# Will this change to a Trainium2 kernel pass its check?

The kernel runs 3 model parts in a row (olmo, olmoed, whisper) on the 8 cores of one Trainium2 chip. It is written with Tile and Bass and kept as a source tree under src/, which a build step joins into one file. The check builds it, runs it in the instruction-level simulator with the race detector on, and compares the outputs with a reference. The source before the change passes.

## The change

~~~diff
--- a/src/common/plan.py
+++ b/src/common/plan.py
@@ -24,7 +24,7 @@
 y_rows 256 olmo.join olmoed.join 2
 own_cols 512 olmo.mlp olmoed.sums
 th 2048 olmo.mlp olmoed.experts
-hid_rows 1024 olmo.mlp olmoed.experts 2
+hid_rows 1024 olmo.mlp olmoed.experts 3
 box0 4096 all.first all.last
 box1 4096 all.first all.last
 box2 4096 all.first all.last
--- a/src/schedule.py
+++ b/src/schedule.py
@@ -77,17 +77,17 @@
         k.stream.forget("olmo_o")
         k.stream.run(1)
     with k.stage("olmo", "mlp"):
-        rows = [m0.first_block(i) for i in range(2)]
-        own = [own_rows(k, "x1_own0", m0.x1T)]
+        rows = [m0.first_block(0)]
+        m1 = mlp.Mlp(k, c1, join.join(k, c1, xT[1]))
+        k.filler.add("mlp1 block", m1.block(0))
+        k.filler.finish("mlp1 block")
+        rows.append(m0.first_block(1))
+        own = [own_rows(k, f"x1_own{m.ch.tb}", m.x1T) for m in (m0, m1)]
         for i in range(2):
             m0.flip(i, rows[i])
         with k.stage("olmoed", "enter"):
             small["olmoed"]["g_a_rows"] = k.sb("g_a_rows", [P, 256], BF)
             spread_rows(k, small["olmoed"]["g_a_rows"][:], small["olmoed"]["g_a"][:])
-        m1 = mlp.Mlp(k, c1, join.join(k, c1, xT[1]))
-        k.filler.add("mlp1 block", m1.block(0))
-        k.filler.finish("mlp1 block")
-        own.append(own_rows(k, "x1_own1", m1.x1T))
         k.stream.run(3)
         m0.first_down()
         k.filler.add("mlp1", m1.rest())
~~~

## Review

The change gives hid_rows a third slot and moves the join for m1 ahead of m0.first_block(1) and the flips. How does schedule.py order the stages up to the olmo mlp stage before the change?

~~~text
$ cat -n src/schedule.py | sed -n '1,80p'
1	from contextlib import ExitStack
2	import concourse.bass as bass
3	from concourse import mybir
4	from src.common import attention, plan as plan_all, qkv
5	from src.common.kernel import Kernel
6	from src.common.owners import own_rows, spread_rows
7	from src.common.proj import project_out
8	from src.common.rope import make_tables
9	from src.common.slots import cut
10	from src.common.types import BF, Chain, P
11	from src.olmo import enter, finish, join, mlp, plan as olmo_plan
12	from src.olmo.config import CFG as OLMO
13	from src.olmoed import enter as e_enter, experts, finish as e_finish, join as e_join, plan as olmoed_plan
14	from src.olmoed.config import CFG as OLMOED
15	from src.whisper import enter as w_enter, heads, mlp as w_mlp, plan as whisper_plan, residual
16	from src.whisper.config import CFG as WHISPER
17	from src.whisper.crossattn import cross_attention
18	from src.whisper.memory import Memory
19	from src.whisper.selfattn import self_attention
20	from src.whisper.vectors import Vectors
21	PLANS = {"all": plan_all.BUFFERS, "olmo": olmo_plan.BUFFERS, "olmoed": olmoed_plan.BUFFERS, "whisper": whisper_plan.BUFFERS}
22	ORDERED = {mybir.EngineType.PE, mybir.EngineType.Activation, mybir.EngineType.DVE, mybir.EngineType.Pool, mybir.EngineType.SP}
23	ROWS = "R (j i) c -> S (R i) (j c)"
24	def small_loads(k, small, vec):
25	    olmoed_plan.load_vectors(k, OLMOED, small["olmoed"])
26	    vec.load()
27	def olmo(k, small, vec):
28	    c0, c1 = Chain(OLMO, 0), Chain(OLMO, 1)
29	    k.stream.run(7)
30	    small_loads(k, small, vec)
31	    k.sp_pid()
32	    w = {n: cut(k.stream.get(f"olmo_{n}"), 16, 256) for n in "qkv"}
33	    with k.stage("olmo", "qkv"):
34	        k.warm(3000)
35	        xT = [enter.flip_prompt(k, small["olmo"]["x"][0], 0)]
36	        tables = make_tables(k, OLMO, small["olmo"]["gain"], small["olmo"]["turn"])
37	        h0 = lambda kt: xT[0][:, kt]
38	        h1 = lambda kt: xT[1][:, kt]
39	        stat = [k.sb(f"qk_stat{tb}", [P, 2]) for tb in range(2)]
40	        rows = k.sb("k_rows", [P, 2 * P])
41	        k.warm(2000)
42	        tq = qkv.turned(k, c0, 0, qkv.project(k, h0, w["q"]), stat[0], tables)
43	        k.warm(1500)
44	        tk = qkv.turned(k, c0, 1, qkv.project(k, h0, w["k"]), stat[0], tables)
45	        qkv.send_stat(k, c0, stat[0])
46	        xT.append(enter.flip_prompt(k, small["olmo"]["x"][1], 1))
47	        q1 = qkv.project(k, h1, w["q"])
48	        qT, kT = zip(attention.flip_both(k, c0, tq, tk))
49	        k1 = qkv.project(k, h1, w["k"])
50	    with k.stage("olmo", "qkv1"):
51	        tq, tk = qkv.turned(k, c1, 0, q1, stat[1], tables), qkv.turned(k, c1, 1, k1, stat[1], tables)
52	        qkv.send_stat(k, c1, stat[1])
53	        v = [qkv.values(k, c0, h0, w["v"])]
54	        k.warm(1500)
55	    with k.stage("olmo", "attend"):
56	        attention.mix(k, c0, attention.exponentials(k, c0, qT[0], kT, rows), v)
57	        w["o"] = cut(k.stream.get("olmo_o"), 16, 256)
58	    with k.stage("olmo", "attend1"):
59	        q1T, k1T = attention.flip_both(k, c1, tq, tk)
60	        v.append(qkv.values(k, c1, h1, w["v"]))
61	        exps = attention.exponentials(k, c1, q1T, [kT[0], k1T], rows)
62	        k.stream.forget("olmo_q", "olmo_k", "olmo_v")
63	    with k.stage("olmo", "proj"):
64	        k.warm(1000)
65	        join.send_output(k, c0, project_out(k, c0, w["o"]), small["olmo"]["g_a2"])
66	        k.stream.run(1, after=k.exchange.arrival["mixes0"])
67	    with k.stage("olmo", "attend1"):
68	        attention.mix(k, c1, exps, v)
69	    with k.stage("olmo", "join"):
70	        k.warm(1500)
71	        gain = k.sb("g_m2_rows", [P, 256], BF)
72	        spread_rows(k, gain[:], small["olmo"]["g_m2"][:])
73	        m0 = mlp.Mlp(k, c0, join.join(k, c0, xT[0]))
74	        k.stream.run(13, after=k.exchange.arrival["y_sums0"])
75	    with k.stage("olmo", "proj1"):
76	        join.send_output(k, c1, project_out(k, c1, w["o"]), small["olmo"]["g_a2"])
77	        k.stream.forget("olmo_o")
78	        k.stream.run(1)
79	    with k.stage("olmo", "mlp"):
80	        rows = [m0.first_block(i) for i in range(2)]
~~~

The plan table in the diff gives th one slot of 2048 bytes and hid_rows two slots before the change. What do first_block, flip, block, rest and first_down do in src/olmo/mlp.py, and which tiles do they allocate?

~~~text
$ cat -n src/olmo/mlp.py | sed -n '1,80p'
1	from src.common.gated import flip_hidden, gated, partial_sums, send_piece
2	from src.common.slots import cut
3	from src.common.types import BF, P
4	class Mlp:
5	    def __init__(self, k, ch, x1T):
6	        self.k, self.ch, self.x1T = k, ch, x1T
7	        with k.stage("olmo", "mlp"):
8	            self.hid = k.sb(f"hid{ch.tb}", [P, 8, P], BF)
9	    def slots(self, which, i):
10	        return [self.k.stream.get(f"olmo_{which}{i}{h}") for h in range(2)]
11	    def new_parts(self):
12	        with self.k.stage("olmo", "down"):
13	            return [self.k.sb(f"part{self.ch.tb}", [P, 512], BF) for _ in range(4)]
14	    def flip(self, i, rows):
15	        flip_hidden(self.k, self.hid[:, 4 * i : 4 * i + 4], rows)
16	    def send(self, n, part):
17	        send_piece(self.k, f"parts{self.ch.tb}", part, n)
18	    def first_block(self, i):
19	        return self.k.pipeline.gated(self.x1T, self.slots("gate", i), self.slots("up", i), 0.5)
20	    def first_down(self):
21	        self.k.pipeline.partial_sums(self.new_parts(), self.hid, [self.k.stream.get(f"olmo_down{u}") for u in range(4)], self.send)
22	    def block(self, i):
23	        k = self.k
24	        def weight(which):
25	            w = [cut(s, 8, 512) for s in self.slots(which, i)]
26	            return lambda kt: w[kt // 8][:, kt % 8]
27	        rows = yield from gated(k, lambda kt: self.x1T[kt // 4][:, kt % 4], weight("gate"), weight("up"), 0.5)
28	        k.stream.forget(*(f"olmo_{w}{i}{h}" for w in ("gate", "up") for h in range(2)))
29	        yield 300
30	        self.flip(i, rows)
31	        yield 300
32	    def down(self):
33	        k = self.k
34	        self.parts = self.new_parts()
35	        w = [cut(k.stream.get(f"olmo_down{u}"), 2, 2048) for u in range(4)]
36	        yield from partial_sums(k, self.parts, self.hid, lambda kt: w[kt // 2][:, kt % 2], 8)
37	        k.stream.forget(*(f"olmo_down{u}" for u in range(4)))
38	    def rest(self):
39	        for part in (self.block(1), self.down()):
40	            yield from part
41	    def send_all(self):
42	        for n, part in enumerate(self.parts):
43	            self.send(n, part)
~~~

The schedule lines of the diff print join.join(k, c1, xT[1]) as what feeds m1. Which tiles does src/olmo/join.py use in join and send_output?

~~~text
$ cat -n src/olmo/join.py | sed -n '1,70p'
1	from src.common.norms import inverse_root, token_rows
2	from src.common.proj import send_token_sums
3	from src.common.types import ACT, ALU, AX, BF, P
4	def send_output(k, ch, y, gain):
5	    nc = k.nc
6	    sq, yg = k.sb(f"y_sq{ch.tb}", [P, 2, P], BF), k.sb(f"y_own{ch.tb}", [P, 2, P], BF)
7	    for b in range(2):
8	        nc.vector.tensor_scalar(yg[:, b], y[:, b], gain[:, b : b + 1], None, ALU.mult)
9	    k.exchange.gather(f"ys{ch.tb}", yg[:].rearrange("p b t -> p (b t)"), "R p c -> S p R c")
10	    nc.scalar.activation(sq[:], y, ACT.Square)
11	    send_token_sums(k, ch, sq)
12	def join(k, ch, xT):
13	    nc = k.nc
14	    sums = k.exchange.receive(f"y_sums{ch.tb}")
15	    total, rows = k.sb("y_total", [P, 1]), k.sb("y_rows", [P, P], BF)
16	    nc.vector.tensor_reduce(total[:], sums.rearrange("p r c -> p c r"), axis=AX, op=ALU.add)
17	    token_rows(k, rows[:], inverse_root(k, "y", total[:], 1, 2048, ch.cfg.eps)[:])
18	    ys = k.exchange.receive(f"ys{ch.tb}").rearrange("p r (b t) -> p (r b) t", b=2)
19	    x1T = []
20	    for q in range(4):
21	        at, scaled = slice(4 * q, 4 * q + 4), k.sb("scaled", [P, 4, P], BF)
22	        x1T.append(k.sb(f"x1T{ch.tb}", [P, 4, P], BF))
23	        nc.vector.tensor_tensor(scaled[:], ys[:, at], rows[:].unsqueeze(1).to_broadcast([P, 4, P]), ALU.mult)
24	        nc.vector.tensor_tensor(x1T[q][:], scaled[:], xT[:, at], ALU.add)
25	    return x1T
~~~

The plan names stages and slots in columns, and the printed lines have not shown the code that turns them into offsets. Which files define the stage, sb, filler and slot handling, and who uses hid_rows?

~~~text
$ grep -rnE 'hid_rows|def (stage|sb|finish|add|run|own_rows|ps|psum|warm|forget)\b|BUFFERS|class ' src
src/olmoed/config.py:1:class CFG:
src/olmoed/plan.py:4:BUFFERS = """
src/olmoed/finish.py:3:def finish(k, x1):
src/whisper/config.py:1:class CFG:
src/whisper/plan.py:6:BUFFERS = """
src/whisper/vectors.py:8:class Vectors:
src/whisper/memory.py:5:class Memory:
src/schedule.py:21:PLANS = {"all": plan_all.BUFFERS, "olmo": olmo_plan.BUFFERS, "olmoed": olmoed_plan.BUFFERS, "whisper": whisper_plan.BUFFERS}
src/schedule.py:197:def run(tc, ins, outs):
src/common/owners.py:9:def own_rows(k, tag, xT):
src/common/filler.py:2:class Filler:
src/common/filler.py:5:    def add(self, name, steps):
src/common/filler.py:18:    def finish(self, name):
src/common/arena.py:6:class Buffer:
src/common/arena.py:28:class Arena:
src/common/banks.py:9:class Banks:
src/common/gated.py:14:    th, hid = k.sb("th", [P, 512]), k.sb("hid_rows", [P, 512], BF)
src/common/stream.py:6:class Stream:
src/common/stream.py:12:    def add(self, name, parts):
src/common/stream.py:16:    def run(self, slots, after=None):
src/common/stream.py:39:    def forget(self, *names):
src/common/consts.py:2:class Consts:
src/common/plan.py:1:BUFFERS = """
src/common/plan.py:27:hid_rows 1024 olmo.mlp olmoed.experts 2
src/common/exchange.py:3:class Exchange:
src/common/types.py:11:class Chain:
src/common/pipeline.py:4:class Pipeline:
src/common/pipeline.py:24:        th, hid = k.sb("th", [P, 512]), k.sb("hid_rows", [P, 512], BF)
src/common/kernel.py:11:class Kernel:
src/common/kernel.py:31:    def stage(self, layer, name):
src/common/kernel.py:36:    def sb(self, tag, shape, dtype=F32):
src/common/kernel.py:38:    def ps(self, tag, shape, dtype=F32):
src/common/kernel.py:44:    def warm(self, ns):
src/build.py:43:class Module:
src/build.py:112:            self.edit(n.lineno, line.index(n.name.encode(), line.index(b"class " if isinstance(n, ast.ClassDef) else b"def ", n.col_offset) + 4), n.name, self.prefix + n.name)
src/olmo/config.py:1:class CFG:
src/olmo/mlp.py:4:class Mlp:
src/olmo/plan.py:4:BUFFERS = """
src/olmo/finish.py:4:def finish(k, ch, x1, gain):
~~~

The listing put hid_rows in src/common/gated.py line 14, src/common/pipeline.py line 24 and plan.py line 27. How does src/common/arena.py place a buffer and its slots?

~~~text
$ cat -n src/common/arena.py | sed -n '1,80p'
1	from src.common.types import BF
2	from src.stages import STAGES
3	GRAIN = 32
4	def up(n):
5	    return (n + GRAIN - 1) // GRAIN * GRAIN
6	class Buffer:
7	    def __init__(self, layer, tag, size, first, last, copies):
8	        self.key, self.size, self.copies = (layer, tag), up(size), copies
9	        self.first, self.last, self.at = STAGES.index(first), STAGES.index(last), None
10	        assert self.first <= self.last, self.key
11	    def meets(self, other):
12	        return self.first <= other.last and other.first <= self.last
13	def read_plan(layer, text):
14	    for line in text.strip().split("\n"):
15	        tag, size, first, last, *more = line.split()
16	        first, last = (s if "." in s else f"{layer}.{s}" for s in (first, last))
17	        yield Buffer(layer, tag, int(size), first, last, int(more[0]) if more else 1)
18	def place(buffers):
19	    placed = []
20	    for b in sorted(buffers, key=lambda b: (-b.size * b.copies, b.first)):
21	        b.at = 0
22	        for other in sorted((o for o in placed if b.meets(o)), key=lambda o: o.at):
23	            if b.at + b.size * b.copies <= other.at:
24	                break
25	            b.at = max(b.at, other.at + other.size * other.copies)
26	        placed.append(b)
27	    return max(b.at + b.size * b.copies for b in placed)
28	class Arena:
29	    def __init__(self, tc, stack, plans):
30	        buffers = [b for layer, text in plans.items() for b in read_plan(layer, text)]
31	        self.size = place(buffers)
32	        self.plan = {b.key: b for b in buffers}
33	        assert len(self.plan) == len(buffers), "a tag is planned twice"
34	        self.pool = stack.enter_context(tc.sbuf_pool(name="arena", bufs=1))
35	        self.count = 0
36	    def tile(self, layer, tag, shape, dtype):
37	        b = self.plan.get((layer, tag)) or self.plan[("all", tag)]
38	        size = 2 if dtype == BF else 4
39	        for n in shape[1:]:
40	            size *= n
41	        assert size <= b.size, f"{b.key}: {size} > {b.size}"
42	        self.count += 1
43	        pad = [128, b.size // (2 if dtype == BF else 4)]
44	        whole = self.pool.tile(pad, dtype, tag=f"{b.key[0]}_{tag}", offset=b.at, bufs=b.copies, name=f"{b.key[0]}_{tag}_{self.count}")
45	        flat = whole[0 : shape[0], 0 : size // (2 if dtype == BF else 4)]
46	        if len(shape) == 2:
47	            return flat
48	        names = "abcdef"[: len(shape) - 1]
49	        return flat.rearrange(f"p ({' '.join(names)}) -> p {' '.join(names)}", **{n: s for n, s in zip(names[:-1], shape[1:-1])})
~~~

The listing showed BUFFERS in src/olmo/plan.py at line 4. Which stages and lifetimes does that plan give hid0, hid1, x1T0, x1T1, scaled, own tiles and their neighbours?

~~~text
$ cat -n src/olmo/plan.py | sed -n '1,80p'
1	from src.common.rope import load_tables
2	from src.common.slots import by_head, columns, shard, tall
3	from src.common.types import P
4	BUFFERS = """
5	x_nat0 4096 all.first qkv
6	x_nat1 4096 all.first qkv
7	rope_gain 1024 all.first qkv
8	rope_turn 512 all.first qkv
9	g_a2 32 all.first proj1
10	g_m2 512 all.first join
11	g_m2_rows 512 join olmoed.experts
12	xT0 4096 qkv join
13	xT1 4096 qkv join1
14	rope_same 4096 qkv qkv1
15	rope_other 4096 qkv qkv1
16	qk_stat0 32 qkv qkv
17	qk_stat1 32 qkv qkv1
18	k_rows 1024 qkv attend1
19	turned00 512 qkv qkv
20	turned10 512 qkv qkv
21	turned01 512 qkv1 attend1
22	turned11 512 qkv1 attend1
23	v0 512 qkv1 join
24	v1 512 attend join
25	qT0 512 qkv attend
26	kT0 512 qkv attend1
27	qT1 512 attend attend1
28	kT1 512 attend attend1
29	sm_s 1024 attend join 2
30	sm_e 512 attend join 2
31	sm_p 512 attend join 2
32	sm_top 32 attend join 2
33	sm_bias 32 attend join 2
34	sm_total 32 attend join 2
35	sm_inv 32 attend join 2
36	qk_scale0 32 attend attend
37	qk_scale1 32 attend1 attend1
38	pT0 512 attend attend
39	pT1 1024 attend1 join
40	mix0 512 attend proj
41	mix1 512 attend1 proj1
42	y_sq0 512 proj join
43	y_own0 512 proj join
44	y_sum0 32 proj join
45	y_sq1 512 proj1 join1
46	y_own1 512 proj1 join1
47	y_sum1 32 proj1 join1
48	scaled 1024 join join1
49	x1T0 1024 join proj1 4
50	x1T1 1024 join1 olmoed.proj 4
51	hid0 2048 mlp join1
52	hid1 2048 join1 olmoed.proj
53	part0 1024 proj1 finish 4
54	part1 1024 finish olmoed.experts 4
55	x1_own0 512 proj1 finish
56	x1_own1 512 join1 olmoed.experts
57	z_part 32 finish olmoed.finish 2
58	z_base 32 finish olmoed.finish 2
59	z_root 32 finish olmoed.finish 2
60	z_scaled 1024 finish olmoed.finish
61	x2_own0 512 finish olmoed.experts
62	x2_own1 512 olmoed.experts whisper.enter
63	"""
64	def plan(k, cfg, small):
65	    nc, ins, add = k.nc, k.ins, k.stream.add
66	    def prompt(tb, queue):
67	        queue.dma_start(out=small["x"][tb][:], in_=ins["olmo_x"][tb * P : (tb + 1) * P, :])
68	    prompt(0, nc.scalar)
69	    load_tables(k, cfg, small["gain"], small["turn"], nc.scalar)
70	    nc.scalar.dma_start(out=small["g_a2"][:], in_=ins["olmo_g_a2"][:].rearrange("(p b) -> p b", b=2))
71	    nc.scalar.dma_start(out=small["g_m2"][:], in_=ins["olmo_g_m2"][:].rearrange("(j c) -> j c", j=8))
72	    add("olmo_q", shard(ins["olmo_w_q"][:, :]))
73	    add("olmo_k", shard(ins["olmo_w_k"][:, :]))
74	    k.stream.small(lambda: prompt(1, nc.sync))
75	    add("olmo_v", shard(ins["olmo_w_v"][:, :]))
76	    add("olmo_o", by_head(ins["olmo_w_o"][:, :]))
77	    for i in range(2):
78	        for w in ("gate", "up"):
79	            for h in range(2):
80	                add(f"olmo_{w}{i}{h}", columns(ins[f"olmo_w_{w}"][:, 512 * i : 512 * i + 512], 4 * h, 4))
~~~

olmo/plan.py gives x1T0 join to proj1 and x1T1 join1 to olmoed.proj, so x1T0 may give its bytes to x1T1 or hid1; arena.py lets two buffers share bytes when their stages do not overlap. The hazards now are shared bytes in the arena after the third hid_rows slot and the reorder, first_block(1) reading x1T0 late, and the gate and up slots. What is the stage order in src/stages.py?

~~~text
$ grep -rnE . src/stages.py
1:STAGES = [
2:    "all.first",
3:    *(f"olmo.{s}" for s in ("enter", "qkv", "qkv1", "attend", "attend1", "proj", "join", "mlp", "proj1", "join1", "finish")),
4:    *(f"olmoed.{s}" for s in ("enter", "qkv", "attend", "proj", "join", "experts", "sums", "finish")),
5:    *(f"whisper.{s}" for s in ("enter", "selfattn", "selfout", "cross", "crossout", "mlp", "down")),
6:    "all.last",
7:]
~~~

arena.py lines 18 to 27 place the largest buffers first, so exact neighbours depend on every plan. Which buffers and sizes does src/whisper/plan.py add to the placement?

~~~text
$ cat -n src/whisper/plan.py | sed -n '1,75p'
1	import concourse.bass as bass
2	from src.common.slots import cut, paired, rows
3	from src.common.types import P
4	from src.whisper.config import CFG, first_column
5	HALF = CFG.kt * 192
6	BUFFERS = """
7	wh_head_bias 32 all.first all.last
8	wh_row_bias 960 all.first all.last
9	wh_ln 96 all.first all.last
10	wh_ln32 160 olmoed.experts all.last
11	wh_up_bias 32 all.first all.last
12	wh_first_gain 512 all.first enter
13	wh_first_bias 512 all.first enter
14	wh_keys 9216 olmoed.finish cross
15	wh_values 4704 olmoed.finish cross
16	wh_memT 7680 olmoed.finish selfout
17	wh_rows_gain 512 olmoed.experts enter
18	wh_rows_bias 512 olmoed.experts enter
19	valid 32 enter enter
20	wh_part 32 enter enter 2
21	wh_neg 32 enter enter
22	wh_base 32 enter enter
23	wh_root 32 enter enter
24	wh_c 1024 enter enter
25	h_own 512 enter enter
26	hT_own 512 enter enter
27	wh_hT 1920 enter down 2
28	wh_x 320 enter selfout
29	wh_q 576 selfattn cross 2
30	wh_k 576 selfattn selfattn
31	wh_v 384 selfattn selfattn
32	wh_d 1152 selfattn selfattn
33	wh_e 576 selfattn selfattn
34	wh_sp 576 selfattn selfattn
35	wh_top3 32 selfattn selfattn
36	wh_total3 32 selfattn selfattn
37	wh_pT 576 selfattn selfattn
38	wh_mix 384 selfattn crossout 2
39	wh_x1 640 selfout crossout
40	wh_x2 640 crossout down
41	wh_cast 320 selfout crossout 2
42	wh_stat 32 selfout crossout 2
43	ln_agg 32 selfout crossout 2
44	ln_base 32 selfout crossout 2
45	ln_root 32 selfout crossout 2
46	ln_flat 2560 selfout crossout
47	wh_top 32 cross cross 2
48	wh_tops 32 cross cross 3
49	wh_p 2304 cross cross 3
50	wh_inv 32 cross cross 2
51	wh_mix_rows 384 cross cross
52	gelu_pre 768 mlp mlp 2
53	gelu_half 768 mlp mlp 2
54	gelu_sq 768 mlp mlp 2
55	gelu_th 768 mlp mlp 2
56	wh_hid 960 mlp down
57	wh_last 320 down down
58	"""
59	def head_cols(slot, i):
60	    return slot[:, HALF * i : HALF * i + HALF].rearrange("p (k c) -> p k c", k=CFG.kt)
61	def out_cols(slot):
62	    return slot[:, HALF : HALF + 1920].rearrange("p (j x c) -> p j x c", j=4, x=3)
63	def head_loads(k, i, name):
64	    at = first_column(k.sp_pid())
65	    src = paired(k.ins[f"whisper_{name}"][:, bass.ds(at, 192)])
66	    return [((lambda s, b=b: head_cols(s, i).rearrange("p (r b) c -> p r b c", b=2)[:, :, b]), src[:, :, b]) for b in range(2)]
67	def out_loads(k, name):
68	    src = k.ins[f"whisper_{name}"][:, :].rearrange("(j x) c -> x j c", x=320)
69	    return [((lambda s, x=x, n=n: out_cols(s)[0:n, :, x]), src[128 * x : 128 * x + n]) for x, n in enumerate((128, 128, 64))]
70	def plan_memory(k, cfg, chunks):
71	    if 0 in chunks:
72	        k.stream.add("wh_ckv", lambda: head_loads(k, 0, "w_ck") + head_loads(k, 1, "w_cv"))
73	    for i in chunks:
74	        mem = k.ins["whisper_mem"][cfg.chunk * i : cfg.chunk * (i + 1), :].rearrange("(f p) c -> p f c", p=P)
75	        k.stream.add(f"wh_mem{i}", [((lambda s, f=f: cut(s, 3, 1280)[:, f]), mem[:, f]) for f in range(3)])
~~~

Placed by size then first stage, x_nat0 lies at 0 and x1T0 (stages 7 to 9) at 0; x1T1 (10 to 15) meets part0 at 4096 and xT1 at 12288, so it also gets 0 to 4096. What do docs/ say about a tile allocated over an older tile and its release?

~~~text
$ grep -rnE '(release|overlap|offset).*(tile|slot|pool)|(tile|slot|pool).*(release|overlap|offset)' docs
(library or docs, not printed)
~~~

schedule.py line 22 prints a set ORDERED with PE, Activation, DVE, Pool and SP, whose use has not been shown. Does run at line 197 make the scheduler keep source order on these engines?

~~~text
$ cat -n src/schedule.py | sed -n '194,240p'
194	    olmoed_plan.plan_products(k, range(4))
195	    olmoed_plan.plan_sums(k, range(4))
196	    whisper_plan.plan_rest(k, WHISPER)
197	def run(tc, ins, outs):
198	    with ExitStack() as stack:
199	        k = Kernel(tc, ins, outs, PLANS, stack)
200	        small = {}
201	        with k.stage("olmo", "enter"):
202	            small["olmo"] = {"gain": k.sb("rope_gain", [1, 512], BF), "turn": k.sb("rope_turn", [P, 2, 2, 64], BF)}
203	            small["olmo"].update(g_a2=k.sb("g_a2", [P, 2], BF), g_m2=k.sb("g_m2", [8, 256], BF))
204	            small["olmo"]["x"] = [k.sb(f"x_nat{tb}", [P, 2048], BF) for tb in range(2)]
205	        with k.stage("olmoed", "enter"):
206	            small["olmoed"] = {"gain": k.sb("rope_gain", [1, 512], BF), "turn": k.sb("rope_turn", [P, 2, 1, 64], BF)}
207	            small["olmoed"].update(g_a=k.sb("g_a", [8, 256], BF), g_m=k.sb("g_m", [P, 16], BF), gates_bf=k.sb("gates_bf", [P, 4], BF))
208	        with k.stage("whisper", "enter"):
209	            vec, memory = Vectors(k), Memory(k, WHISPER)
210	        with tc.manual_schedule(engines=ORDERED):
211	            plan_stream(k, small)
212	            k.dve_pid()
213	            k.make_consts()
214	            x2, m1, second = olmo(k, small, vec)
215	            x3 = olmoed(k, small["olmoed"], vec, memory, x2, m1, second)
216	            whisper(k, x3, memory, vec)
~~~

run holds source order through manual_schedule on the ORDERED engines. What does src/common/owners.py read from x1T in own_rows, and on which engines?

~~~text
$ cat -n src/common/owners.py | sed -n '1,40p'
1	import concourse.bass as bass
2	from src.common.pe import accumulate
3	from src.common.types import BF, P
4	def summed(k, parts):
5	    z = k.ps("mm", [P, 512])[:, 0:256]
6	    pick = k.consts.pick[:].rearrange("p j x i -> p j (x i)")
7	    accumulate(k.nc, z, ((pick[:, j], parts[:, 256 * j : 256 * j + 256]) for j in range(8)))
8	    return z
9	def own_rows(k, tag, xT):
10	    nc = k.nc
11	    mine, rows = k.sb("own_cols", [P, 2, 8, 16], BF), k.sb(tag, [P, 256], BF)
12	    tiles = xT if isinstance(xT, list) else [xT]
13	    n = 8 // len(tiles)
14	    for q, x in enumerate(tiles):
15	        own = x[:, :, bass.ds(k.dve_pid() * 16, 16)]
16	        nc.vector.tensor_copy(mine[:, :, n * q : n * q + n], own.rearrange("p (j b) i -> p b j i", b=2))
17	    tr = k.ps("tr", [P, 8, P], BF)
18	    for b in range(2):
19	        nc.tensor.transpose(tr[:, b], mine[:, b].rearrange("p j i -> p (j i)"), k.consts.ident_bf[:])
20	    nc.scalar.copy(rows[:].rearrange("p (c b) -> p b c", b=2), tr[:, 0:2])
21	    return rows
22	def flipped(k, tag, rows):
23	    nc = k.nc
24	    tr, out = k.ps("tr", [P, 8, P], BF), k.sb(tag, [P, 16, 16], BF)
25	    for b in range(2):
26	        nc.tensor.transpose(tr[:, b], rows.rearrange("p (c b) -> p b c", b=2)[:, b], k.consts.ident_bf[:])
27	    nc.vector.tensor_copy(out[:].rearrange("p (j b) i -> p b j i", b=2), tr[:, 0:2].rearrange("p b (j i) -> p b j i", i=16))
28	    return out
29	def spread_rows(k, out, chunks):
30	    n, acc = chunks.shape[0], k.ps("small", [P, 256])
31	    k.nc.tensor.matmul(acc[:], k.consts.spread[0:n], chunks, start=True, stop=True)
32	    k.nc.scalar.copy(out, acc[:])
~~~

own_rows reads x1T on DVE. The docs grep pointed to 02-tile.md, from line 48 on, for offsets. What happens when an older tile whose bytes are overwritten is used again afterwards?

~~~text
$ cat -n docs/trainium-docs/programming-models/02-tile.md | sed -n '44,96p'
(library or docs, not printed)
~~~

The docs say Tile makes a first write over older bytes wait for the older tiles' last use. The overlap decides: x1T0 and x1T1 share bytes 0 to 4096, and own_rows of m0 follows join.py line 24 on DVE. Does the build report a deadlock?

## Verdict

1. The change writes join for chain 1, and m1.block(0), ahead of first_block(1) and own_rows for m0. Both later steps still read x1T0 (mlp.py line 19, owners.py line 16).
2. olmo/plan.py lines 49 and 50 give x1T0 stages join to proj1 and x1T1 join1 to olmoed.proj. In stages.py line 3 these do not meet. Under arena.py lines 18 to 27, xT0 lies at 8192, xT1 at 12288 and part0 at 4096, so x1T0 and x1T1 both get 0 to 4096 (4 x 1024). The 3072-byte hid_rows is placed after them.
3. Before, schedule.py lines 80 and 81 finished the x1T0 reads before line 87 wrote x1T1.
4. Now DVE writes x1T1 (join.py line 24) before the own_rows copy of x1T0 on DVE. Lines 22 and 210 of schedule.py fix that order. Tile makes the x1T1 write wait for x1T0's last use, which stands behind it on DVE: a cycle. PE closes another: m1's products need x1T1 and stand before first_block(1), which reads x1T0.
5. Other hazards: hid_rows (gated.py line 14, pipeline.py line 24) has three slots for rows[0], m1 and rows[1]; block(0) forgets gate and up 0 (mlp.py line 28), while first_block(1) uses 1 (line 19). Arena growth was not summed in full and stays open, likely small. The cycle weighs most.

Forecast: deadlock.

## The check

~~~text
tile_stack_olmo_olmoed_whisper.py: 47 modules, 1650 lines
E   concourse.bass_interp.DeadlockException: Deadlock detected!
E   Tile w_olmoed_up00_1106 (needed by I-3513, InstRemoteWaitInc from src/common/stream.py:30) is waiting for a slot of tag 'slot' of pool 'ring' (bufs=18); all of that tag's slots are held by w_olmo_down0_772, w_olmo_down1_778, w_olmo_down2_784, w_olmo_down3_790, w_olmo_gate00_211, w_olmo_gate01_217, w_olmo_gate10_748, w_olmo_gate11_754, w_olmo_up00_223, w_olmo_up01_675, w_olmo_up10_760, w_olmo_up11_766, w_olmoed_gate00_816, w_olmoed_gate01_871, w_olmoed_k_801, w_olmoed_o_811, w_olmoed_q_796, w_olmoed_v_806.
E   Tile olmo_x1T1_143_950 (needed by I-952, InstTensorTensor from src/olmo/join.py:24) is waiting for a slot of tag 'olmo_x1T1' of pool 'arena' (bufs=4); live tiles on the bytes of that tag's free slots: olmo_x1T0_125_731, olmo_x1T0_127_735, olmo_x1T0_129_739, olmo_x1T0_131_743.
E   If the tiles on a line above must be live at the same time, raise bufs= for their tag or give some of them another tag.
E   If tiles on the same bytes must be live at the same time, give one of them other bytes, for example with offset= or a larger ring window.
Core 0 deadlocked waiting for tile slot w_olmoed_up00_1106 (space=SB, bytes=1048576, tag=Some("slot_ring_101")) in I-3513
Core 0 deadlocked waiting for tile slot olmo_x1T1_143_950 (space=SB, bytes=131072, tag=Some("olmo_x1T1_arena_95")) in I-952
(cores stuck: [0]; every core's waits and its program are in check.log)
1 failed
~~~

## Finding the cause

The verdict's result answers yes: the build stopped with a deadlock, x1T1 waiting at join.py line 24 for the bytes of four live x1T0 tiles. This patch lengthens x1T0's planned life in olmo/plan.py line 49 to join1. Does the changed kernel build and pass with both tensors on their own bytes?

The message names olmo_x1T1, needed by join.py line 24, which waits for bytes held by four live x1T0 tiles. olmo/plan.py line 49 ends x1T0 at proj1 and line 50 starts x1T1 at join1, so place() in arena.py lines 18 to 27 puts both at 0 to 4096. The change moved the join for chain 1 ahead of first_block(1) and own_rows for m0. Those two still read x1T0, and the own_rows copy (owners.py line 16) is behind join.py line 24 on DVE, whose order schedule.py lines 22 and 210 fix. The write therefore waits for a read that is behind it. The ring's wait for w_olmoed_up00 likely follows from this, since block(0), which would free slots, needs x1T1.

~~~diff
--- a/src/olmo/plan.py
+++ b/src/olmo/plan.py
@@ -46,7 +46,7 @@
 y_own1 512 proj1 join1
 y_sum1 32 proj1 join1
 scaled 1024 join join1
-x1T0 1024 join proj1 4
+x1T0 1024 join join1 4
 x1T1 1024 join1 olmoed.proj 4
 hid0 2048 mlp join1
 hid1 2048 join1 olmoed.proj
~~~

The two lifetimes now meet at join1, so x1T1 moves to 8192 to 12288 between part0 and xT1, and x1T0 stays at 0 to 4096. The build likely finishes without a deadlock, and the kernel likely passes on all cores.

~~~text
tile_stack_olmo_olmoed_whisper.py: 47 modules, 1650 lines
Relative error of output 0 in the simulator: 5.200e-03
Relative error of output 1 in the simulator: 6.083e-03
Relative error of output 2 in the simulator: 7.068e-03
1 passed
~~~

## Why

src/olmo/plan.py ended x1T0 at proj1 and began x1T1 at join1, so place() in src/common/arena.py could give both the same bytes. The change wrote chain 1's join ahead of first_block(1) and own_rows for m0, which still read x1T0. The own_rows copy then stood behind the x1T1 write of src/olmo/join.py line 24 on DVE, listed in ORDERED. Tile's scheduler stopped the build with x1T1 waiting on four live x1T0 tiles. Ending x1T0 at join1 was the patch's one edit, and the kernel passed. The runs do not separate the DVE cycle from the PE one, nor isolate the ring's wait for w_olmoed_up00. To carry away: with x1T0 planned to proj1, finishing its reads before chain 1's join passed and reading it afterwards deadlocked, while the later reads passed with x1T0 planned to join1.

Read before the verdict: src/schedule.py:1-80, src/olmo/mlp.py:1-80, src/olmo/join.py:1-70, src/common/arena.py:1-80, src/olmo/plan.py:1-80, src/whisper/plan.py:1-75, src/schedule.py:194-240, src/common/owners.py:1-40, docs/trainium-docs/programming-models/02-tile.md:44-96.
